# Will this change to a Trainium2 kernel pass its check?

The kernel runs 3 model parts in a row (unet, mamba780, pythia1b) on the 8 cores of one Trainium2 chip. It is written with Tile and Bass and kept as a source tree under src/, which a build step joins into one file. The check builds it, runs it in the instruction-level simulator with the race detector on, and compares the outputs with a reference. The source before the change passes.

## The change

~~~diff
--- a/src/common/consts.py
+++ b/src/common/consts.py
@@ -30,6 +30,7 @@
     g.affine_select(out=by_group, in_=by_group, compare_op=OP.not_equal, fill=1.0, base=0, pattern=[[0, 4], [-1, 4], [0, 8]], channel_multiplier=1)
     g.memset(s.identf[:], 0.0)
     diagonal(nc, s.identf[:], 128, 1.0)
+    g.memset(s.ones[:], 1.0)
     g.memset(s.mhalf[:], -0.5)
     g.memset(s.epsc[:, 0:1], 0.0)
     g.memset(s.epsc[:, 1:2], 1e-6)
@@ -49,7 +50,6 @@
 def third(k):
     nc, s = k.nc, k.s
     g = nc.gpsimd
-    g.memset(s.ones[:], 1.0)
     g.memset(s.onesf[:], 1.0)
     g.memset(s.negmask[:], 0.0)
     g.affine_select(out=s.negmask[:], in_=s.negmask[:], compare_op=OP.is_ge, fill=NEG, base=0, pattern=[[1, 128]], channel_multiplier=-1)
--- a/src/common/exchange.py
+++ b/src/common/exchange.py
@@ -1,6 +1,6 @@
 from contextlib import contextmanager
 from src.common.types import GROUP
-LOCAL = 2
+LOCAL = 3
 @contextmanager
 def opened(k, outs, pieces):
     with k.tc.collective(replica_groups=GROUP, shared_outs=outs, sems=pieces + LOCAL) as cc:
--- a/src/common/stream.py
+++ b/src/common/stream.py
@@ -6,11 +6,17 @@
         for dst, src in parts:
             k.nc.sync.dma_start(out=dst, in_=src).then_inc(k.ring[slot], 16)
         done[(k.ring[slot], 16 * len(parts))] = [tensor[:]]
-def now(k, name, loads, queue=None):
-    done, q = {}, queue or k.nc.sync
+def now(k, name, loads):
+    done = {}
     with k.tc.tile_critical(name=name, done=done):
-        for slot, tensor, parts in loads:
+        issue(k, done, loads)
+def start(k, x, vectors, weights):
+    done = {}
+    with k.tc.tile_critical(name="first_loads", done=done):
+        issue(k, done, x)
+        for slot, tensor, parts in vectors:
             for dst, src in parts:
-                q.dma_start(out=dst, in_=src).then_inc(k.ring[slot], 16)
+                k.nc.scalar.dma_start(out=dst, in_=src).then_inc(k.ring[slot], 16)
             done[(k.ring[slot], 16 * len(parts))] = [tensor[:]]
+        issue(k, done, weights, [(k.ring[slot], 16 * len(parts))])
 
--- /dev/null
+++ b/src/common/warm.py
@@ -0,0 +1,5 @@
+def warm(k, n, bank):
+    for _ in range(n):
+        m = k.nc.tensor.matmul(k.bank(bank), lhsT=k.s.ident[:], rhs=k.s.ones[:, 0:1].broadcast_to([128, 512]), start=True, stop=True)
+    m.then_inc(k.pe, 1)
+
--- a/src/loads.py
+++ b/src/loads.py
@@ -10,9 +10,10 @@
 def by_chunk(w, src):
     return [(w[:], src.rearrange("(c p) n -> p c n", p=128))]
 def start(k):
+    return [(0, k.s.xt, [(k.s.xt[:], k.i["unet_x"][:, :].rearrange("(a p) c -> p a c", p=128))])]
+def first(k):
     s, i = k.s, k.i
-    return [(0, s.xt, [(s.xt[:], i["unet_x"][:, :].rearrange("(a p) c -> p a c", p=128))]),
-            (1, s.wc1, taps(s.wc1, i["unet_w_c1"])),
+    return [(1, s.wc1, taps(s.wc1, i["unet_w_c1"])),
             (2, s.kn, [(s.kn[:], i["pythia1b_k_past"][:, 0].rearrange("b s e -> s b e"))])]
 def conv0(k):
     s, i = k.s, k.i
@@ -26,21 +27,18 @@
             (6, s.wo0, [(s.wo0[:], by_head[0])]), (7, s.wo1, [(s.wo1[:], by_head[1])])]
 def qkv(k):
     s, i = k.s, k.i
-    return [(8, s.wdt, repeated(s.wdt, i["mamba780_w_dt"][:, :])), (9, s.wu, repeated(s.wu, k.own(i["mamba780_w_u"][:, :], 384)))]
+    return [(8, s.wdt, repeated(s.wdt, i["mamba780_w_dt"][:, :])), (9, s.wu, repeated(s.wu, k.own(i["mamba780_w_u"][:, :], 384))),
+            (10, s.wbc, repeated(s.wbc, i["mamba780_w_u"][:, 3072:3328]))]
 def scores(k):
     s, i = k.s, k.i
-    return [(10, s.wbc, repeated(s.wbc, i["mamba780_w_u"][:, 3072:3328])), (11, s.wz, repeated(s.wz, i["mamba780_w_z"][:, :]))]
-def proj(k):
-    s, i = k.s, k.i
-    return [(0, s.wmo, by_chunk(s.wmo, i["mamba780_w_o"][:, :]))]
+    return [(11, s.wz, repeated(s.wz, i["mamba780_w_z"][:, :])), (3, s.pk, by_chunk(s.pk, i["pythia1b_w_k"][:, :])),
+            (4, s.pv, by_chunk(s.pv, i["pythia1b_w_v"][:, :])), (0, s.wmo, by_chunk(s.wmo, i["mamba780_w_o"][:, :]))]
 def project(k):
     s, i = k.s, k.i
-    return [(1, s.pup, by_chunk(s.pup, i["pythia1b_w_up"][:, :])), (3, s.pk, by_chunk(s.pk, i["pythia1b_w_k"][:, :]))]
+    return [(1, s.pup, by_chunk(s.pup, i["pythia1b_w_up"][:, :])), (2, s.po, by_chunk(s.po, i["pythia1b_w_o"][:, :]))]
 def tail(k):
     s, i = k.s, k.i
-    return [(4, s.pv, by_chunk(s.pv, i["pythia1b_w_v"][:, :])), (5, s.val, [(s.val[:], i["pythia1b_v_past"][:, 0].rearrange("b s e -> s b e"))])]
+    return [(5, s.val, [(s.val[:], i["pythia1b_v_past"][:, 0].rearrange("b s e -> s b e"))])]
 def down(k, first, last):
     return [(6 + n, k.s.pdown, [(k.s.pdown[:, 2 * n : 2 * n + 2, :], k.i["pythia1b_w_down"][256 * n : 256 * n + 256, :].rearrange("(c p) n -> p c n", p=128))]) for n in range(first, last)]
-def norm(k):
-    return [*down(k, 1, 4), (0, k.s.po, by_chunk(k.s.po, k.i["pythia1b_w_o"][:, :]))]
 
--- a/src/mamba/intake.py
+++ b/src/mamba/intake.py
@@ -2,27 +2,37 @@
 from src.common.types import FN, OP
 from src.mamba.config import CHUNKS, CUT, D, EPS, ORDER, OUT, T, UH
 def chunk(s, c):
-    return getattr(s, f"xf{c % 5}")[:, c // 5, :] if c < 10 else s.xe[:, c - 10, :]
+    return getattr(s, f"xf{c % 5}")[:, c // 5, :]
+def prepare(k):
+    g, s = k.nc.gpsimd, k.s
+    g.memset(s.sel5[:], 0.0)
+    g.affine_select(out=s.sel5[:], in_=s.sel5[:], compare_op=OP.not_equal, fill=1.0, base=0, pattern=[[-1, 5], [1, 128]], channel_multiplier=-5)
+    g.memset(s.u[:, :, UH - 3 : UH], 0.0)
+    g.memset(s.ones96[:], 1.0)
 def local_moves(k):
     nc, s = k.nc, k.s
-    nc.gpsimd.memset(s.u[:, :, UH - 3 : UH], 0.0)
-    nc.gpsimd.memset(s.ones96[:], 1.0)
-    for c in ORDER[0:10]:
-        n = 26 if c < 6 else 25
-        nc.sync.dma_start(out=s.xe[c // 2 : 5 * (n - 1) + c // 2 + 1 : 5, c % 2, :], in_=chunk(s, c)[0:n])
     nc.sync.dma_start(out=k.y0d[:, 1280:1536], in_=k.y0d[:, 0:256])
     mine = bass.ds(k.pid * OUT, OUT)
     nc.sync.dma_start(out=s.xres24[:], in_=k.y0d[CUT:T, mine])
     nc.sync.dma_start(out=s.xres[:], in_=k.y0d[0:T, mine].rearrange("(a p) c -> p a c", p=128))
     nc.sync.dma_start(out=k.o[0][:, :], in_=k.y0d[:, 0:1280])
+def repeat(k):
+    for n in range(2):
+        for a in range(5):
+            m = k.nc.tensor.matmul(k.bank(n, 128, T), lhsT=k.s.sel5[:, a, :], rhs=chunk(k.s, 2 * a + n)[0:26], start=a == 0, stop=a == 4)
+        m.then_inc(k.pe, 1)
 def gains(k):
     for i, c in enumerate(ORDER):
-        k.nc.vector.tensor_scalar(k.s.xg[:, c, :], chunk(k.s, c), k.s.gamf[:, c : c + 1], None, OP.mult).then_inc(k.dve, 1)
+        if c >= 10:
+            k.nc.vector.wait_ge(k.pe, i)
+        k.nc.vector.tensor_scalar(k.s.xg[:, c, :], chunk(k.s, c) if c < 10 else k.bank(c - 10, 128, T), k.s.gamf[:, c : c + 1], None, OP.mult).then_inc(k.dve, 1)
 def squares(k):
     for i, c in enumerate(ORDER):
         if i >= 4:
             k.nc.scalar.wait_ge(k.pe, i - 3)
-        k.nc.scalar.activation(k.s.sq[:, i % 4, :], chunk(k.s, c), FN.Square).then_inc(k.act, 1)
+        if c >= 10:
+            k.nc.scalar.wait_ge(k.dve, i + 1)
+        k.nc.scalar.activation(k.s.sq[:, i % 4, :], chunk(k.s, c) if c < 10 else k.bank(c - 10, 128, T), FN.Square).then_inc(k.act, 1)
 def summed(k, i):
     k.nc.tensor.wait_ge(k.act, i + 1)
     for tt in range(3):
--- a/src/mamba/plan.py
+++ b/src/mamba/plan.py
@@ -9,7 +9,7 @@
     *[(f"xf{n}", "late", 2560 + 1536 * n, (128, 2, 384), BF) for n in range(5)],
     *[(f"mgall{n}", "late", 6144 * (n % 2), (128, 8, 384), BF) for n in range(3)],
     ("xg", "act", 0, (128, 12, 384), BF),
-    ("xe", "act", 9216, (128, 2, 384), BF),
+    ("sel5", "act", 9216, (26, 5, 128), BF),
     ("act5", "act", 10752, (128, 5, 384), BF),
     ("gate", "act", 14592, (128, 3, 384), BF),
     ("rbc", "act", 16896, (128, 384), F32),
--- a/src/mamba/project.py
+++ b/src/mamba/project.py
@@ -4,9 +4,9 @@
 from src.mamba.config import CHUNKS, CUT, ORDER, T, TAIL, UH
 BANK = (4, 5, 0, 1, 4)
 CONV = (2, 7, 6, 2, 7)
-READY = (11, 12, 16, 18, 21)
+READY = (13, 14, 18, 20, 23)
 SCALED = (15, 16, 17, 18, 26)
-DONE = (19, 20, 22, 23, 25)
+DONE = (21, 22, 24, 25, 27)
 CONV_FREE = (0, 0, 0, 15, 16)
 def taps(k):
     for t in range(5):
@@ -28,6 +28,8 @@
             m = t.matmul(k.bank(CONV[n], 128, T), lhsT=s.dtap[:, n, j, :], rhs=s.u[:, n, UH - 3 + j : UH - 3 + j + T], start=j == 0, stop=j == 3)
         m.then_inc(k.pe, 1)
     for i, c in enumerate(ORDER):
+        if i == 10:
+            intake.repeat(k)
         t.wait_ge(k.dve, i + 1)
         last = [tile(0, c, i), tile(1, c, i), t.matmul(k.bank(6, 96, T), lhsT=s.wdt96[:, c, :], rhs=s.xg[:, c, :], start=i == 0, stop=i == CHUNKS - 1)]
         if i == CHUNKS - 1:
@@ -36,6 +38,7 @@
         if i:
             intake.summed(k, i - 1)
     intake.summed(k, CHUNKS - 1)
+    t.wait_ge(k.act, 12)
     whole(2)
     intake.spread(k)
     whole(3)
@@ -55,14 +58,14 @@
         v.wait_ge(k.pe, READY[n])
         v.tensor_mul(s.u[:, n, UH : UH + T], k.bank(BANK[n], 128, T), s.rbc[:]).then_inc(k.dve, 1)
     intake.gains(k)
-    intake.root(k, pe=15, dve=12)
+    intake.root(k, pe=17, dve=12)
     v.wait_ge(k.act, 13)
     v.tensor_mul(s.rem[:], k.bank(6, 96, T), s.rbc[0:96]).then_inc(k.dve, 1)
     for n in range(4):
         scaled(n)
     steps.running_sum(k, act=14, dve=18)
     scaled(4)
-    v.wait_ge(k.pe, 24)
+    v.wait_ge(k.pe, 26)
     v.tensor_tensor(s.gate24[:], k.bank(5, 128, 3 * TAIL).rearrange("p (n t) -> p n t", n=3), s.rbc[:, CUT:T].unsqueeze(1).broadcast_to([128, 3, TAIL]), OP.mult).then_inc(k.dve, 1)
 def scalar_engine(k):
     s, a = k.s, k.nc.scalar
@@ -70,7 +73,7 @@
         a.wait_ge(k.pe, DONE[n])
         a.activation(s.act5[:, n, :], k.bank(CONV[n], 128, T), FN.Silu).then_inc(k.act, 1)
     intake.squares(k)
-    a.wait_ge(k.pe, 17)
+    a.wait_ge(k.pe, 19)
     a.copy(s.rbc[:], k.bank(3, 128, T)).then_inc(k.act, 1)
     steps.positive(k, dve=14)
     for n in range(4):
@@ -80,10 +83,10 @@
     silu(4)
 def project(k, loads):
     s = k.s
-    x = [getattr(s, f"xf{n}")[:] for n in range(5)] + [s.xe[:]]
-    done = {(k.pe, 25): [s.wu[:], s.wbc[:], s.wz[:], s.wdt96[:], s.dtap[:], s.ones[:], s.identf[:], s.u[:], s.sq[:], s.rt[:], s.xg[:], *k.whole(*range(8))],
-            (k.act, 20): [*x, s.act5[:], s.gate24[:], s.dtv[:], s.sq[:], s.rbc[:], s.dtc[:], *k.whole(2, 6, 7)],
-            (k.dve, 27): [*x, s.xg[:], s.gamf[:], s.u[:], s.rem[:], s.run[:], s.parts[:], s.hi[:], s.rt[:], s.rbc[:], s.gate24[:], s.ones96[:], s.dtc[:], *k.whole(0, 4, 5, 6, 7)],
+    x = [getattr(s, f"xf{n}")[:] for n in range(5)] + [s.sel5[:]]
+    done = {(k.pe, 27): [*x, s.wu[:], s.wbc[:], s.wz[:], s.wdt96[:], s.dtap[:], s.ones[:], s.identf[:], s.u[:], s.sq[:], s.rt[:], s.xg[:], *k.whole(*range(8))],
+            (k.act, 20): [*x[:5], s.act5[:], s.gate24[:], s.dtv[:], s.sq[:], s.rbc[:], s.dtc[:], *k.whole(0, 2, 6, 7)],
+            (k.dve, 27): [*x[:5], s.xg[:], s.gamf[:], s.u[:], s.rem[:], s.run[:], s.parts[:], s.hi[:], s.rt[:], s.rbc[:], s.gate24[:], s.ones96[:], s.dtc[:], *k.whole(0, 4, 5, 6, 7)],
             (k.pool, 1): [s.rt[:], s.mhalf[:]]}
     with k.tc.tile_critical(name="mamba_project", done=done):
         stream.issue(k, done, loads, [(k.dve, 10)])
--- a/src/schedule.py
+++ b/src/schedule.py
@@ -9,8 +9,7 @@
         mamba(k)
         pythia(k)
 def unet(k):
-    stream.now(k, "first_loads", loads.start(k))
-    stream.now(k, "unet_vectors", vectors.residues(k), k.nc.scalar)
+    stream.start(k, loads.start(k), vectors.residues(k), loads.first(k))
     consts.first(k)
     consts.second(k)
     k.read_index()
@@ -30,8 +29,9 @@
     u_at.attend(k, loads.scores(k))
     steps.prepare(k)
     vectors.turn_pythia(k)
+    m_in.prepare(k)
     cache.turn_keys(k, 8, 12, (4, 5))
-    proj.output(k, loads.proj(k))
+    proj.output(k)
 def mamba(k):
     m_in.local_moves(k)
     m_pr.project(k, loads.project(k))
@@ -43,7 +43,7 @@
     ssd.gate(k, 2)
     ssd.grams(k)
 def pythia(k):
-    p_in.norm(k, loads.norm(k))
+    p_in.norm(k, loads.down(k, 1, 4))
     for a in range(2):
         ssd.pair(k, a)
         m_out.send(k, a)
--- a/src/unet/conv.py
+++ b/src/unet/conv.py
@@ -2,6 +2,7 @@
 from src.common.groupnorm import constants, scale_and_bias
 from src.common.types import FN, OP
 from src.common.vectors import UNET
+from src.common.warm import warm
 from src.unet.config import BIAS, SCALE, T, TAPS
 from src.unet.intake import pieces, silu
 ORDER = (1, 0, 2)
@@ -40,8 +41,8 @@
     h, out = pieces(k, src), pieces(k, dst)
     with exchange.opened(k, [p[:] for p in out], 5) as cc:
         used = [*constants(s), *k.whole(0, 2, 7)]
-        done = {(k.pe, 9): [w[:], *(p[:] for p in h), s.qsel[:], s.vrow_u[:], s.rsel[:], s.pb[:], *([s.ident[:], s.x0a[:], s.x0q[:], s.x0b[:]] if which else [])],
-                (k.pool, 1): used}
+        done = {(k.pe, 9): [w[:], *(p[:] for p in h), s.qsel[:], s.vrow_u[:], s.rsel[:], s.pb[:], *([s.x0a[:], s.x0q[:], s.x0b[:]] if which else [])],
+                (k.pe, 10): [s.ident[:], s.ones[:], *k.whole(6)], (k.pool, 1): used}
         if which:
             done |= {(k.dve, 12): [s.hla[:], *used], (k.act, 4): [s.hlb[:], s.x1a[:], s.x1b[:], s.pb[:], *used]}
         else:
@@ -52,6 +53,7 @@
             a.wait_ge(k.pe, 5)
             a.copy(s.pb[:], k.bank(2)).then_inc(k.act, 1)
             scale_and_bias(k, (1, k.bank(1, 128, 128), 6), (0, k.bank(0), 8), vg, vb, pe=8, dve=0, pool=0)
+            warm(k, 14, 6)
             if which:
                 a.wait_ge(k.pe, 7)
                 a.copy(s.x1b[:], k.bank(3, 32)).then_inc(k.act, 1)
--- a/src/unet/intake.py
+++ b/src/unet/intake.py
@@ -2,6 +2,7 @@
 from src.common.groupnorm import constants, scale_and_bias
 from src.common.types import FN
 from src.common.vectors import UNET, turn_residues
+from src.common.warm import warm
 from src.unet.config import BIAS, SCALE, T
 def pieces(k, which):
     return [getattr(k.s, f"h{which}{n}") for n in range(5)]
@@ -17,7 +18,7 @@
     out = pieces(k, "a")
     with exchange.opened(k, [p[:] for p in out], 5) as cc:
         used = [*constants(s), *k.whole(0, 2, 7)]
-        done = {(k.pe, 5): [s.xt[:], s.ident[:], s.vrow_u[:]], (k.act, 3): [s.x0a[:], s.x0b[:], s.x0q[:]], (k.act, 4): [s.hla[:]], (k.act, 5): [s.hlb[:], *used], (k.dve, 12): [*used, *k.whole(6)], (k.pool, 1): used}
+        done = {(k.pe, 5): [s.xt[:], s.vrow_u[:]], (k.pe, 6): [s.ident[:], s.ones[:], *k.whole(5)], (k.act, 3): [s.x0a[:], s.x0b[:], s.x0q[:]], (k.act, 4): [s.hla[:]], (k.act, 5): [s.hlb[:], *used], (k.dve, 12): [*used, *k.whole(6)], (k.pool, 1): used}
         with k.tc.tile_critical(name="unet_intake", done=done):
             for g in range(4):
                 m = t.matmul(k.bank(1, 128, 128)[32 * g : 32 * g + 32], lhsT=s.xt[:, g, 4:160:5], rhs=s.ident[:], start=True, stop=True)
@@ -34,6 +35,7 @@
                 nc.scalar.wait_ge(sem, count)
                 nc.scalar.copy(dst[:], src).then_inc(k.act, 1)
             scale_and_bias(k, (1, k.bank(1, 128, 128), 1), (0, k.bank(0), 2), UNET.index("g_r1"), UNET.index("b_r1"), pe=4, dve=0, pool=0, vectors=4)
+            warm(k, 18, 5)
             silu(k, (11, 12))
         exchange.gather(k, cc, exchange.channels(out, s.hla, s.hlb, T))
 
--- a/src/unet/plan.py
+++ b/src/unet/plan.py
@@ -31,9 +31,9 @@
     ("negm", "act", 39040, (128, 12), BF),
     ("rec", "act", 39072, (128, 12), F32),
     ("vaug", "act", 39168, (128, 4, 3, 66), BF),
-    ("y0a", "act", 33408, (128, 512), BF),
-    ("y0b", "act", 34432, (32, 512), BF),
-    ("y0tok", "act", 35456, (128, 4, 160), BF),
+    ("y0b", "w_unet", 12288, (32, 512), BF),
+    ("y0tok", "w_unet", 13312, (128, 4, 160), BF),
+    ("y0a", "w_unet", 14592, (128, 512), BF),
     ("pt0", "late", 2560, (128, 4, 512), BF),
     ("pt1", "late", 6656, (128, 4, 512), BF),
     ("mixtok0", "w_unet", 0, (128, 4, 64), BF),
--- a/src/unet/proj.py
+++ b/src/unet/proj.py
@@ -1,8 +1,8 @@
-from src.common import exchange, stream
+from src.common import exchange
 from src.common.types import OP
 from src.common.vectors import UNET
 from src.unet.config import T
-def output(k, loads):
+def output(k):
     nc, s = k.nc, k.s
     t, v, a = nc.tensor, nc.vector, nc.scalar
     steps = [(s.wos[:, i, :], s.mixs_all[:].rearrange("p r f -> p (r f)")[:, i * T : i * T + T]) for i in range(4)]
@@ -13,7 +13,6 @@
         done = {(k.pe, 2): [s.wos[:], s.wo0[:], s.wo1[:], s.mixs_all[:], s.mix0_all[:], s.mix1_all[:]], (k.pe, 5): [s.qsel[:], s.pb[:], s.ident[:]],
                 (k.dve, 1): [s.y0a[:]], (k.dve, 2): [s.y0b[:], s.x1a[:], s.x1b[:], s.uvec[:], *k.whole(0, 2)], (k.act, 3): [s.y0tok[:], s.pb[:], *k.whole(2, 4, 5)]}
         with k.tc.tile_critical(name="unet_proj", done=done):
-            stream.issue(k, done, loads, [(k.pe, 1)])
             for lo, hi in ((0, 4), (4, 12), (12, 20)):
                 for n in range(lo, hi):
                     m = t.matmul(k.bank(2)[32 * (n % 4) : 32 * (n % 4) + 32], lhsT=steps[n][0][:, 4:160:5], rhs=steps[n][1], start=n < 4, stop=n >= 16)
~~~

## Review

The change moves loads, adds a warm matmul helper, replaces tile xe by sel5 and relocates y0a, y0b and y0tok. Which files make up src?

~~~text
$ wc -l src/*
    1 src/NAME
  206 src/build.py
   33 src/common/arena.py
   71 src/common/consts.py
   25 src/common/exchange.py
   41 src/common/groupnorm.py
   26 src/common/kit.py
   15 src/common/stream.py
    8 src/common/types.py
   77 src/common/vectors.py
   45 src/loads.py
   27 src/main.py
   11 src/mamba/config.py
   41 src/mamba/intake.py
   55 src/mamba/output.py
   52 src/mamba/plan.py
   92 src/mamba/project.py
   60 src/mamba/ssd.py
   27 src/mamba/steps.py
   64 src/mamba/tail.py
   19 src/pythia/cache.py
    8 src/pythia/config.py
   94 src/pythia/heads.py
   51 src/pythia/intake.py
   35 src/pythia/output.py
   42 src/pythia/plan.py
   59 src/schedule.py
  101 src/unet/attention.py
    5 src/unet/config.py
   71 src/unet/conv.py
   38 src/unet/intake.py
   45 src/unet/plan.py
   48 src/unet/proj.py
   33 src/unet/qkv.py
 1626 total
~~~

The list shows 33 Python sources, with src/schedule.py at 59 lines giving the order of phases. In what order does src/schedule.py run the phases, so that lifetimes of moved tiles can be compared?

~~~text
$ cat -n src/schedule.py | sed -n '1,59p'
1	from src import loads
2	from src.common import consts, stream, vectors
3	from src.mamba import intake as m_in, output as m_out, project as m_pr, ssd, steps, tail as m_tail
4	from src.pythia import cache, heads, intake as p_in, output as p_out
5	from src.unet import attention as u_at, conv, intake as u_in, proj, qkv as u_qkv
6	def run(k):
7	    with k.tc.manual_schedule():
8	        unet(k)
9	        mamba(k)
10	        pythia(k)
11	def unet(k):
12	    stream.now(k, "first_loads", loads.start(k))
13	    stream.now(k, "unet_vectors", vectors.residues(k), k.nc.scalar)
14	    consts.first(k)
15	    consts.second(k)
16	    k.read_index()
17	    stream.now(k, "unet_biases", vectors.heads(k))
18	    u_in.intake(k)
19	    conv.first(k, loads.conv0(k))
20	    stream.now(k, "mamba_vectors", vectors.mamba(k))
21	    consts.third(k)
22	    vectors.turn_heads(k)
23	    cache.turn_keys(k, 0, 4, (4, 5))
24	    conv.second(k, loads.conv1(k))
25	    stream.now(k, "pythia_vectors", vectors.pythia(k))
26	    vectors.turn_mamba(k)
27	    m_pr.taps(k)
28	    cache.turn_keys(k, 4, 8, (4, 5))
29	    u_qkv.project(k, loads.qkv(k))
30	    u_at.attend(k, loads.scores(k))
31	    steps.prepare(k)
32	    vectors.turn_pythia(k)
33	    cache.turn_keys(k, 8, 12, (4, 5))
34	    proj.output(k, loads.proj(k))
35	def mamba(k):
36	    m_in.local_moves(k)
37	    m_pr.project(k, loads.project(k))
38	    m_tail.tail(k, loads.tail(k))
39	    ssd.gate(k, 0)
40	    m_out.tail(k, loads.down(k, 0, 1))
41	    p_in.receive(k)
42	    ssd.gate(k, 1)
43	    ssd.gate(k, 2)
44	    ssd.grams(k)
45	def pythia(k):
46	    p_in.norm(k, loads.norm(k))
47	    for a in range(2):
48	        ssd.pair(k, a)
49	        m_out.send(k, a)
50	    m_out.part(k, 0)
51	    ssd.pair(k, 2)
52	    m_out.send(k, 2)
53	    heads.heads(k)
54	    p_in.residual(k)
55	    p_out.down(k)
56	    m_out.part(k, 1)
57	    m_out.part(k, 2)
58	    p_out.finish(k)
59	    m_out.finish(k)
~~~

The tile placement of the unet phase lies in src/unet/plan.py at 45 lines. Which tiles share the bytes of w_unet with the moved y0a, y0b and y0tok?

~~~text
$ cat -n src/unet/plan.py | sed -n '1,45p'
1	from src.common.types import BF, F32
2	TENSORS = [
3	    ("wc1", "w_unet", 0, (128, 3, 10, 160), BF),
4	    ("wc2", "w_unet", 9600, (128, 3, 10, 160), BF),
5	    ("wqkv", "w_unet", 19200, (128, 10, 576), BF),
6	    ("wo0", "w_unet", 30720, (64, 8, 160), BF),
7	    ("wo1", "late", 0, (64, 8, 160), BF),
8	    ("wos", "w_unet", 33280, (64, 4, 160), BF),
9	    *[(f"ha{n}", "act", 2048 * n, (128, 2, 512), BF) for n in range(5)],
10	    *[(f"hb{n}", "act", 10240 + 2048 * n, (128, 2, 512), BF) for n in range(5)],
11	    ("mix0_all", "w_unet", 4096, (64, 8, 512), BF),
12	    ("mix1_all", "act", 10240, (64, 8, 512), BF),
13	    ("mixs_all", "act", 18432, (64, 8, 256), BF),
14	    ("x1a", "act", 22528, (128, 512), F32),
15	    ("x1b", "act", 24576, (32, 512), F32),
16	    ("x0a", "act", 26624, (128, 512), BF),
17	    ("x0b", "act", 27648, (32, 512), BF),
18	    ("x0q", "act", 28672, (128, 128), BF),
19	    ("hla", "act", 28928, (128, 512), BF),
20	    ("hlb", "act", 29952, (32, 512), BF),
21	    ("pb", "act", 30976, (128, 512), BF),
22	    ("qtmp", "act", 30976, (64, 256), F32),
23	    ("nrm", "act", 32000, (128, 32), F32),
24	    ("xt", "act", 32128, (128, 4, 160), BF),
25	    ("q0", "act", 33408, (65, 512), BF),
26	    ("q1", "act", 34432, (65, 512), BF),
27	    ("qs", "act", 35456, (65, 256), BF),
28	    ("k0", "act", 35968, (65, 512), BF),
29	    ("k1", "act", 36992, (65, 512), BF),
30	    ("ks", "act", 38016, (65, 512), BF),
31	    ("negm", "act", 39040, (128, 12), BF),
32	    ("rec", "act", 39072, (128, 12), F32),
33	    ("vaug", "act", 39168, (128, 4, 3, 66), BF),
34	    ("y0a", "act", 33408, (128, 512), BF),
35	    ("y0b", "act", 34432, (32, 512), BF),
36	    ("y0tok", "act", 35456, (128, 4, 160), BF),
37	    ("pt0", "late", 2560, (128, 4, 512), BF),
38	    ("pt1", "late", 6656, (128, 4, 512), BF),
39	    ("mixtok0", "w_unet", 0, (128, 4, 64), BF),
40	    ("mixtok1", "w_unet", 512, (128, 4, 64), BF),
41	    ("mixtoks", "w_unet", 1024, (128, 2, 64), BF),
42	    ("mix0", "w_unet", 1280, (64, 512), BF),
43	    ("mix1", "w_unet", 2304, (64, 512), BF),
44	    ("mixs", "w_unet", 3328, (64, 256), BF),
45	]
~~~

src/common/arena.py with 33 lines likely turns plan rows into memory. How does it place tiles?

~~~text
$ cat -n src/common/arena.py | sed -n '1,33p'
1	from types import SimpleNamespace
2	from src.common.types import BF, F32, P
3	TOTAL = 212480
4	ZONES = {
5	    "w_unet": (0, 34560),
6	    "w_mamba": (34560, 36256),
7	    "w_pythia": (70816, 77824),
8	    "late": (148640, 12288),
9	    "const": (160928, 10752),
10	    "act": (171680, 40800),
11	}
12	SIZE = {BF: 2, F32: 4}
13	def width(shape, dtype):
14	    n = SIZE[dtype]
15	    for d in shape[1:]:
16	        n *= d
17	    return n
18	def place(nc, plans):
19	    nc.alloc_sbuf_tensor("slab_head", [P, 8], F32)
20	    base = nc.sbuf_base + (-nc.sbuf_base) % 128
21	    nc.alloc_sbuf_tensor("slab", [P, (TOTAL + 128) // 4], F32)
22	    s = SimpleNamespace()
23	    for name, zone, offset, shape, dtype in (row for plan in plans for row in plan):
24	        start, size = ZONES[zone]
25	        assert offset % 32 == 0 and offset + width(shape, dtype) <= size, (name, offset, width(shape, dtype), size)
26	        setattr(s, name, nc.alloc_sbuf_tensor_at(name, list(shape), dtype, offset=base + start + offset))
27	    return s
28	def banks(nc):
29	    out = []
30	    for b in (0, 2):
31	        pair = nc.alloc_psum_tensor(f"bank{b}", [P, 1024], F32)
32	        out += [(pair, 0), (pair, 512)]
33	    return out + [(nc.alloc_psum_tensor(f"bank{b}", [P, 512], F32), 0) for b in range(4, 8)]
~~~

Those lines show w_unet at slab 0 to 34560, with mixs ending at 3840, mix0_all spanning 4096 to 12288, so y0b, y0tok, y0a at 12288, 13312, 14592 to 15616 avoid them but lie on wc2 (9600 to 19200). The change places sel5 at act 9216 to 10496 (5 times 128 times 2 bytes), while mix1_all starts at act 10240. Main open hazard: prepare now precedes proj.output. Where does src/unet/proj.py read mix1_all and write y0a, y0b and y0tok?

~~~text
$ cat -n src/unet/proj.py | sed -n '1,48p'
1	from src.common import exchange, stream
2	from src.common.types import OP
3	from src.common.vectors import UNET
4	from src.unet.config import T
5	def output(k, loads):
6	    nc, s = k.nc, k.s
7	    t, v, a = nc.tensor, nc.vector, nc.scalar
8	    steps = [(s.wos[:, i, :], s.mixs_all[:].rearrange("p r f -> p (r f)")[:, i * T : i * T + T]) for i in range(4)]
9	    steps += [(w[:, r, :], mix[:, r, :]) for w, mix in ((s.wo0, s.mix0_all), (s.wo1, s.mix1_all)) for r in range(8)]
10	    xf = [getattr(s, f"xf{n}") for n in range(5)]
11	    rows = k.y0d[:, 0:1280].rearrange("(a p) c -> p a c", p=128)
12	    with exchange.opened(k, [*(p[:] for p in xf), rows], 6) as cc:
13	        done = {(k.pe, 2): [s.wos[:], s.wo0[:], s.wo1[:], s.mixs_all[:], s.mix0_all[:], s.mix1_all[:]], (k.pe, 5): [s.qsel[:], s.pb[:], s.ident[:]],
14	                (k.dve, 1): [s.y0a[:]], (k.dve, 2): [s.y0b[:], s.x1a[:], s.x1b[:], s.uvec[:], *k.whole(0, 2)], (k.act, 3): [s.y0tok[:], s.pb[:], *k.whole(2, 4, 5)]}
15	        with k.tc.tile_critical(name="unet_proj", done=done):
16	            stream.issue(k, done, loads, [(k.pe, 1)])
17	            for lo, hi in ((0, 4), (4, 12), (12, 20)):
18	                for n in range(lo, hi):
19	                    m = t.matmul(k.bank(2)[32 * (n % 4) : 32 * (n % 4) + 32], lhsT=steps[n][0][:, 4:160:5], rhs=steps[n][1], start=n < 4, stop=n >= 16)
20	                if hi == 20:
21	                    m.then_inc(k.pe, 1)
22	                for n in range(lo, hi):
23	                    for q in range(4):
24	                        m = t.matmul(k.bank(0)[32 * q : 32 * q + 32], lhsT=steps[n][0][:, q:160:5], rhs=steps[n][1], start=n == 0, stop=n == 19)
25	            m.then_inc(k.pe, 1)
26	            a.wait_ge(k.pe, 1)
27	            a.copy(s.pb[:], k.bank(2)).then_inc(k.act, 1)
28	            t.wait_ge(k.act, 1)
29	            t.matmul(k.bank(1, 32), lhsT=s.qsel[:], rhs=s.pb[:], start=True, stop=True).then_inc(k.pe, 1)
30	            for tile, (y, x1, ps) in enumerate(((s.y0a, s.x1a, k.bank(0)), (s.y0b, s.x1b, k.bank(1, 32)))):
31	                v.wait_ge(k.pe, 2 + tile)
32	                v.scalar_tensor_tensor(y[:], ps, s.uvec[0 : ps.shape[0], UNET.index("b_o"), tile : tile + 1], x1[:], OP.add, OP.add).then_inc(k.dve, 1)
33	            t.wait_ge(k.dve, 1)
34	            for g in range(4):
35	                m = t.matmul(k.bank(4, 128, 128, g * 128), lhsT=s.y0a[:, g * 128 : g * 128 + 128], rhs=s.ident[:], start=True, stop=True)
36	            m.then_inc(k.pe, 1)
37	            t.wait_ge(k.dve, 2)
38	            for g in range(4):
39	                m = t.matmul(k.bank(5, 128, 32, 32 * g), lhsT=s.y0b[:, g * 128 : g * 128 + 128], rhs=s.ident[0:32, 0:32], start=True, stop=True)
40	            m.then_inc(k.pe, 1)
41	            tok = s.y0tok[:].rearrange("p g (m r) -> p g r m", r=5)
42	            a.wait_ge(k.pe, 4)
43	            for g in range(4):
44	                m = a.copy(tok[:, g, 0:4, :], k.bank(4, 128, 128, g * 128).rearrange("p (r m) -> p r m", r=4))
45	            m.then_inc(k.act, 1)
46	            a.wait_ge(k.pe, 5)
47	            a.copy(tok[:, :, 4, :], k.bank(5, 128, 128).rearrange("p (g m) -> p g m", g=4)).then_inc(k.act, 1)
48	        exchange.gather(k, cc, [*exchange.channels(xf, s.y0a, s.y0b, 384), (rows, s.y0tok[:], "R p a c -> S p a (R c)", None)])
~~~

This comes after prepare in the changed order. How do the libraries treat a tensor placed by alloc_sbuf_tensor_at over another one's bytes: as an error at build, a checked read, or plain data?

~~~text
$ grep -rnE 'alloc_sbuf_tensor_at|uninit|stale|another tensor|overwritten|last writer|clobber|poison' lib/concourse
(library or docs, not printed)
~~~

The hits name check_uninitialized_reads at lib/concourse/timeline_sim.py line 176 and the poison fill in bass_interp.py. How does the simulator judge a read whose bytes another named tensor wrote last?

~~~text
$ grep -rnE 'check_uninitialized_reads|[Uu]ninitialized|last written (by|through)|different (tensor|allocation|memory)|stale read|wrong tensor|not owned|overlap.*(alloc|memloc|tensor)' lib/concourse
(library or docs, not printed)
~~~

The hits point to lib/concourse/bass_interp_rust.pyi lines 453 to 465, which concern the tensor through which the bytes of a read were written. What exactly does that option demand of a read in SBUF?

~~~text
$ cat -n lib/concourse/bass_interp_rust.pyi | sed -n '440,480p'
(library or docs, not printed)
~~~

Those lines say that with the option on, as it is by default, a read raises on unwritten bytes or on another tensor's, and that the tracker works per byte, so the mix1_all overlap likely fires as a bad read unless an earlier failure stops the run. Earlier hazards: warm and its counts. Where do PE increments, waits and bank 6 stand in src/unet/conv.py?

~~~text
$ cat -n src/unet/conv.py | sed -n '1,71p'
1	from src.common import exchange, stream
2	from src.common.groupnorm import constants, scale_and_bias
3	from src.common.types import FN, OP
4	from src.common.vectors import UNET
5	from src.unet.config import BIAS, SCALE, T, TAPS
6	from src.unet.intake import pieces, silu
7	ORDER = (1, 0, 2)
8	def step(k, w, piece, r, n, tile):
9	    c, j = n // TAPS, ORDER[n % TAPS]
10	    lo, hi = max(0, 1 - j), T - max(0, j - 1)
11	    for q in range(4) if tile == 0 else ((6 * r + n) % 4,):
12	        m = k.nc.tensor.matmul(k.bank(2 * tile)[32 * q : 32 * q + 32, lo:hi], lhsT=w[:, j, 5 * c + r, 4 if tile else q : 160 : 5],
13	                               rhs=piece[:, c, lo + j - 1 : hi + j - 1], start=False, stop=6 * r + n >= (26 if tile else 29))
14	    return m
15	def tensor_engine(k, which, w, h):
16	    s, t = k.s, k.nc.tensor
17	    for q in range(4):
18	        t.matmul(k.bank(0)[32 * q : 32 * q + 32], lhsT=s.vrow_u[:, q:160:5], rhs=s.rsel[:, which : which + 1].broadcast_to([10, T]), start=True, stop=False)
19	        t.matmul(k.bank(2)[32 * q : 32 * q + 32], lhsT=s.vrow_u[:, 4:160:5], rhs=s.rsel[:, (2 if q else which) : (3 if q else which + 1)].broadcast_to([10, T]), start=True, stop=False)
20	    if which:
21	        t.matmul(k.bank(0), lhsT=s.ident[:], rhs=s.x0a[:], start=False, stop=False)
22	        t.matmul(k.bank(1, 128, 128), lhsT=s.ident[:], rhs=s.x0q[:], start=True, stop=False)
23	        t.matmul(k.bank(3, 32), lhsT=s.ident[0:32, 0:32], rhs=s.x0b[:], start=True, stop=False)
24	    for r, piece in enumerate(h):
25	        for n in range(6):
26	            m = step(k, w, piece, r, n, 1)
27	        m.then_inc(k.pe, 1)
28	        for n in range(6):
29	            if r == 4 and n == 4:
30	                t.wait_ge(k.act, 1)
31	                for g in range(4):
32	                    m = t.matmul(k.bank(1, 128, 128)[32 * g : 32 * g + 32], lhsT=s.qsel[:], rhs=s.pb[:, 128 * g : 128 * g + 128], start=not which, stop=True)
33	                m.then_inc(k.pe, 1)
34	                t.matmul(k.bank(3, 32), lhsT=s.qsel[:], rhs=s.pb[:], start=not which, stop=True).then_inc(k.pe, 1)
35	            m = step(k, w, piece, r, n, 0)
36	    m.then_inc(k.pe, 1)
37	def conv(k, which, w, src, dst, vg, vb, loads):
38	    nc, s, n = k.nc, k.s, k.s.nrm
39	    a = nc.scalar
40	    h, out = pieces(k, src), pieces(k, dst)
41	    with exchange.opened(k, [p[:] for p in out], 5) as cc:
42	        used = [*constants(s), *k.whole(0, 2, 7)]
43	        done = {(k.pe, 9): [w[:], *(p[:] for p in h), s.qsel[:], s.vrow_u[:], s.rsel[:], s.pb[:], *([s.ident[:], s.x0a[:], s.x0q[:], s.x0b[:]] if which else [])],
44	                (k.pool, 1): used}
45	        if which:
46	            done |= {(k.dve, 12): [s.hla[:], *used], (k.act, 4): [s.hlb[:], s.x1a[:], s.x1b[:], s.pb[:], *used]}
47	        else:
48	            done |= {(k.dve, 11): used, (k.act, 2): [s.hla[:]], (k.act, 3): [s.hlb[:], s.pb[:], *used]}
49	        with k.tc.tile_critical(name=f"unet_conv{which}", done=done):
50	            stream.issue(k, done, loads, [(k.pe, 4)])
51	            tensor_engine(k, which, w, h)
52	            a.wait_ge(k.pe, 5)
53	            a.copy(s.pb[:], k.bank(2)).then_inc(k.act, 1)
54	            scale_and_bias(k, (1, k.bank(1, 128, 128), 6), (0, k.bank(0), 8), vg, vb, pe=8, dve=0, pool=0)
55	            if which:
56	                a.wait_ge(k.pe, 7)
57	                a.copy(s.x1b[:], k.bank(3, 32)).then_inc(k.act, 1)
58	                a.wait_ge(k.dve, 4)
59	                a.copy(s.x1a[:], k.bank(0)).then_inc(k.act, 1)
60	                a.wait_ge(k.dve, 11)
61	                a.activation(s.hlb[:], k.bank(3, 32), FN.Identity, bias=n[0:32, BIAS + 1 : BIAS + 2], scale=n[0:32, SCALE + 1 : SCALE + 2]).then_inc(k.act, 1)
62	                nc.vector.wait_ge(k.act, 3)
63	                nc.vector.wait_ge(k.dve, 11)
64	                nc.vector.tensor_scalar(s.hla[:], k.bank(0), n[:, SCALE : SCALE + 1], n[:, BIAS : BIAS + 1], OP.mult, OP.add).then_inc(k.dve, 1)
65	            else:
66	                silu(k, (10, 11))
67	        exchange.gather(k, cc, exchange.channels(out, s.hla, s.hlb, T))
68	def first(k, loads):
69	    conv(k, 0, k.s.wc1, "a", "b", UNET.index("g_r2"), UNET.index("b_r2"), loads)
70	def second(k, loads):
71	    conv(k, 1, k.s.wc2, "b", "a", UNET.index("g_at"), UNET.index("b_at"), loads)
~~~

src/unet/conv.py gives PE 5 from line 27, 6 and 7 from lines 33 and 34, 8 from line 36; the ninth is not in that file. Warm adds one after scale_and_bias and writes bank 6. Which PE increments, banks and waits does src/common/groupnorm.py hold?

~~~text
$ cat -n src/common/groupnorm.py | sed -n '1,41p'
1	from src.common.types import OP
2	from src.unet.config import BIAS, GROUP, MG, MV, RSTD, SCALE, ST, VAR
3	def scale_and_bias(k, first, second, vg, vb, pe, dve, pool, vectors=0):
4	    nc, n, start = k.nc, k.s.nrm, dve
5	    v, t = nc.vector, nc.tensor
6	    for i, (tile, ap, ready) in enumerate((first, second)):
7	        st, mv = n[:, ST + 6 * tile : ST + 6 * tile + 6], n[:, MV + 3 * tile : MV + 3 * tile + 3]
8	        v.wait_ge(k.pe, ready)
9	        v.bn_stats(st, ap).then_inc(k.dve, 1)
10	        v.wait_ge(k.dve, dve + 3 * i + 1)
11	        v.bn_aggr(mv[:, 0:2], st).then_inc(k.dve, 1)
12	        v.wait_ge(k.dve, dve + 3 * i + 2)
13	        v.scalar_tensor_tensor(mv[:, 2:3], mv[:, 0:1], mv[:, 0:1], mv[:, 1:2], OP.mult, OP.add).then_inc(k.dve, 1)
14	    if vectors:
15	        v.wait_ge(k.pe, vectors)
16	        v.tensor_copy(k.s.uvec[:], k.bank(6, 128, 32).rearrange("p (n r) -> p r n", n=2)[:, 0:10, :]).then_inc(k.dve, 1)
17	        dve += 1
18	    parts = [(k.s.ga, n[:, MV : MV + 3 : 2]), (k.s.gb, n[:, MV + 3 : MV + 6 : 2])]
19	    t.matmul(k.bank(7, 128, 2), lhsT=k.s.identf[:], rhs=k.s.epsc[:], start=True, stop=False)
20	    for i, tile in enumerate((first[0], second[0])):
21	        t.wait_ge(k.dve, start + 3 * i + 3)
22	        m = t.matmul(k.bank(7, 128, 2), lhsT=parts[tile][0][:], rhs=parts[tile][1], start=False, stop=i == 1)
23	    m.then_inc(k.pe, 1)
24	    mean, square = n[:, GROUP : GROUP + 1], n[:, GROUP + 1 : GROUP + 2]
25	    g, b = k.s.uvec[:, vg, :], k.s.uvec[:, vb, :]
26	    v.wait_ge(k.pe, pe + 1)
27	    v.tensor_copy(n[:, GROUP : GROUP + 2], k.bank(7, 128, 2)).then_inc(k.dve, 1)
28	    v.wait_ge(k.dve, dve + 7)
29	    v.scalar_tensor_tensor(n[:, VAR : VAR + 1], mean, mean, square, OP.mult, OP.subtract, reverse1=True).then_inc(k.dve, 1)
30	    v.tensor_scalar(n[:, MG : MG + 2], g, mean, None, OP.mult).then_inc(k.dve, 1)
31	    nc.gpsimd.wait_ge(k.dve, dve + 8)
32	    nc.gpsimd.tensor_tensor(n[:, RSTD : RSTD + 1], n[:, VAR : VAR + 1], k.s.mhalf[:], OP.pow).then_inc(k.pool, 1)
33	    v.wait_ge(k.dve, dve + 9)
34	    v.wait_ge(k.pool, pool + 1)
35	    rstd = n[:, RSTD : RSTD + 1]
36	    v.tensor_scalar(n[:, SCALE : SCALE + 2], g, rstd, None, OP.mult)
37	    for tile in range(2):
38	        v.scalar_tensor_tensor(n[:, BIAS + tile : BIAS + tile + 1], n[:, MG + tile : MG + tile + 1], rstd, b[:, tile : tile + 1],
39	                               OP.mult, OP.subtract, reverse1=True).then_inc(k.dve, 1)
40	def constants(s):
41	    return [s.nrm[:], s.uvec[:], s.ga[:], s.gb[:], s.mhalf[:], s.identf[:], s.epsc[:]]
~~~

Line 23 of src/common/groupnorm.py gives the ninth PE increment, waited for at line 26 as pe plus 1, so warm's tenth comes after and no conv wait printed exceeds 9; that hazard is closed by those lines. In src/unet/intake.py, does warm on bank 5 collide with another use or count?

~~~text
$ cat -n src/unet/intake.py | sed -n '1,38p'
1	from src.common import exchange
2	from src.common.groupnorm import constants, scale_and_bias
3	from src.common.types import FN
4	from src.common.vectors import UNET, turn_residues
5	from src.unet.config import BIAS, SCALE, T
6	def pieces(k, which):
7	    return [getattr(k.s, f"h{which}{n}") for n in range(5)]
8	def silu(k, dve):
9	    s, n = k.s, k.s.nrm
10	    for tile, (dst, src) in enumerate(((s.hla, k.bank(0)), (s.hlb, k.bank(3, 32)))):
11	        rows = slice(0, src.shape[0])
12	        k.nc.scalar.wait_ge(k.dve, dve[tile])
13	        k.nc.scalar.activation(dst[:], src, FN.Silu, bias=n[rows, BIAS + tile : BIAS + tile + 1], scale=n[rows, SCALE + tile : SCALE + tile + 1]).then_inc(k.act, 1)
14	def intake(k):
15	    nc, s = k.nc, k.s
16	    t = nc.tensor
17	    out = pieces(k, "a")
18	    with exchange.opened(k, [p[:] for p in out], 5) as cc:
19	        used = [*constants(s), *k.whole(0, 2, 7)]
20	        done = {(k.pe, 5): [s.xt[:], s.ident[:], s.vrow_u[:]], (k.act, 3): [s.x0a[:], s.x0b[:], s.x0q[:]], (k.act, 4): [s.hla[:]], (k.act, 5): [s.hlb[:], *used], (k.dve, 12): [*used, *k.whole(6)], (k.pool, 1): used}
21	        with k.tc.tile_critical(name="unet_intake", done=done):
22	            for g in range(4):
23	                m = t.matmul(k.bank(1, 128, 128)[32 * g : 32 * g + 32], lhsT=s.xt[:, g, 4:160:5], rhs=s.ident[:], start=True, stop=True)
24	            m.then_inc(k.pe, 1)
25	            for g in range(4):
26	                for r in range(4):
27	                    m = t.matmul(k.bank(0, 128, 128, 128 * g)[32 * r : 32 * r + 32], lhsT=s.xt[:, g, r:160:5], rhs=s.ident[:], start=True, stop=True)
28	            m.then_inc(k.pe, 1)
29	            for g in range(4):
30	                m = t.matmul(k.bank(3, 32, 128, 128 * g), lhsT=s.xt[:, g, 4:160:5], rhs=s.ident[:], start=True, stop=True)
31	            m.then_inc(k.pe, 1)
32	            turn_residues(k).then_inc(k.pe, 1)
33	            for dst, src, sem, count in ((s.x0q, k.bank(1, 128, 128), k.dve, 1), (s.x0a, k.bank(0), k.dve, 4), (s.x0b, k.bank(3, 32), k.pe, 3)):
34	                nc.scalar.wait_ge(sem, count)
35	                nc.scalar.copy(dst[:], src).then_inc(k.act, 1)
36	            scale_and_bias(k, (1, k.bank(1, 128, 128), 1), (0, k.bank(0), 2), UNET.index("g_r1"), UNET.index("b_r1"), pe=4, dve=0, pool=0, vectors=4)
37	            silu(k, (11, 12))
38	        exchange.gather(k, cc, exchange.channels(out, s.hla, s.hlb, T))
~~~

Line 32 is the fourth PE increment, line 23 of groupnorm the fifth, warm the sixth with no printed wait above 5 and no bank 5 use in src/unet/intake.py; that is closed. Which lines in the whole of src touch mix1_all, and does any rewrite it between attend and proj.output?

~~~text
$ grep -rnE 'mix1_all|LOCAL|\bxe\b' src
src/mamba/intake.py:5:    return getattr(s, f"xf{c % 5}")[:, c // 5, :] if c < 10 else s.xe[:, c - 10, :]
src/mamba/intake.py:12:        nc.sync.dma_start(out=s.xe[c // 2 : 5 * (n - 1) + c // 2 + 1 : 5, c % 2, :], in_=chunk(s, c)[0:n])
src/mamba/project.py:83:    x = [getattr(s, f"xf{n}")[:] for n in range(5)] + [s.xe[:]]
src/mamba/plan.py:12:    ("xe", "act", 9216, (128, 2, 384), BF),
src/common/exchange.py:3:LOCAL = 2
src/common/exchange.py:6:    with k.tc.collective(replica_groups=GROUP, shared_outs=outs, sems=pieces + LOCAL) as cc:
src/common/exchange.py:11:        mine = cc.sems[n % LOCAL - LOCAL]
src/common/exchange.py:12:        if n >= LOCAL:
src/common/exchange.py:13:            cc.wait_inc(mine, left, acquire_for_writing=[moves[n - LOCAL][1]], block_collective=True)
src/common/exchange.py:15:    for n in range(max(0, len(moves) - LOCAL), len(moves)):
src/common/exchange.py:16:        cc.wait_inc(cc.sems[n % LOCAL - LOCAL], left, acquire_for_writing=[moves[n][1]], block_collective=True)
src/unet/proj.py:9:    steps += [(w[:, r, :], mix[:, r, :]) for w, mix in ((s.wo0, s.mix0_all), (s.wo1, s.mix1_all)) for r in range(8)]
src/unet/proj.py:13:        done = {(k.pe, 2): [s.wos[:], s.wo0[:], s.wo1[:], s.mixs_all[:], s.mix0_all[:], s.mix1_all[:]], (k.pe, 5): [s.qsel[:], s.pb[:], s.ident[:]],
src/unet/plan.py:12:    ("mix1_all", "act", 10240, (64, 8, 512), BF),
src/unet/attention.py:92:    with exchange.opened(k, [s.mixs_all[:], s.mix0_all[:], s.mix1_all[:]], 3) as cc:
src/unet/attention.py:101:        exchange.gather(k, cc, [(dst[:], src[:], "R p f -> S p R f", None) for dst, src in ((s.mixs_all, s.mixs), (s.mix0_all, s.mix0), (s.mix1_all, s.mix1))])
~~~

The grep over src shows mix1_all written at src/unet/attention.py line 101 and read through src/unet/proj.py line 9, with no rewrite between. So prepare's memset of sel5 lands between that gather and the matmul reads in src/unet/proj.py lines 9 to 24. Does the check report a bad read of mix1_all in unet_proj?

## Verdict

1. The change replaces xe by sel5 at act 9216 and fills it in prepare, before proj.output; xe was filled in local_moves, after proj.output (src/schedule.py 34 to 36).
2. Fires: sel5 takes 5*128*2 = 1280 bytes, so it ends at 9216+1280 = 10496. mix1_all starts at 10240 (src/unet/plan.py 12). attend gathers mix1_all (attention.py 101); prepare then writes its first 256 bytes on partitions 0 to 25; proj.py 9, 19 and 24 read them. With the option on, as by default, a read of bytes last written through another tensor raises (bass_interp_rust.pyi 461 to 463).
3. Warm: the increments are conv's tenth and intake's sixth, after the last waits (groupnorm.py 23 and 26); ones is filled first. Closed.
4. y0b, y0tok and y0a at w_unet 12288 to 15616 miss mix0_all (4096 to 12288), wo0 and wos. Closed.

Forecast: bad read.

## The check

~~~text
tile_stack_unet_mamba780_pythia1b.py: 33 modules, 1478 lines
E   concourse.bass_interp.WorkerFailure: Worker process crashed during simulation: 1 (exit code 1), 2 (exit code 1), 3 (exit code 1), 5 (exit code 1), 6 (exit code 1), 7 (exit code 1), 8 (exit code 1)
E   Worker 1 raised RuntimeError: Attempt to read data for sbuf tensor timed_kernel/mix1_all_144 (id: 58) accessed memory that's potentially conflicting with
E     - timed_kernel/sel5_192 (debug: Some(OpDebugInfo(OpDebugInfoData { op_name: None, tensorizer_id: None, filename: Some("tile_stack_unet_mamba780_pythia1b.py"), lineno: Some(1301), bass_funcname: Some("common_arena__place"), kernel_name: Some("test_tile_stack_unet_mamba780_pythia1b:timed_kernel"), 
E    [len(self.mem_ids) = 184]
E   caused by RuntimeError: in instruction I-1578: OpDebugInfo(OpDebugInfoData { op_name: None, tensorizer_id: None, filename: Some("tile_stack_unet_mamba780_pythia1b.py"), lineno: Some(1151), bass_funcname: Some("unet_proj__output"), kernel_name: Some("test_tile_stack_unet_mamba780_pythia1b:timed_kernel"), 
E   (The other workers' errors are in this exception's `raised`, and on stderr.)
1 failed
~~~

## Finding the cause

The message names mix1_all read in unet_proj after sel5 was placed on its bytes. A free 1280 bytes is needed from prepare to the end of mamba_project; w_unet 15616 to 16896 is a candidate after y0a. Which tensors in the whole of src are placed in w_unet, and where does sel5 occur?

~~~text
$ grep -rnE '"w_unet"|sel5' src
src/mamba/intake.py:8:    g.memset(s.sel5[:], 0.0)
src/mamba/intake.py:9:    g.affine_select(out=s.sel5[:], in_=s.sel5[:], compare_op=OP.not_equal, fill=1.0, base=0, pattern=[[-1, 5], [1, 128]], channel_multiplier=-5)
src/mamba/intake.py:22:            m = k.nc.tensor.matmul(k.bank(n, 128, T), lhsT=k.s.sel5[:, a, :], rhs=chunk(k.s, 2 * a + n)[0:26], start=a == 0, stop=a == 4)
src/mamba/project.py:86:    x = [getattr(s, f"xf{n}")[:] for n in range(5)] + [s.sel5[:]]
src/mamba/plan.py:12:    ("sel5", "act", 9216, (26, 5, 128), BF),
src/pythia/plan.py:3:    ("pdown", "w_unet", 0, (128, 8, 2048), BF),
src/pythia/plan.py:17:    ("hwm", "w_unet", 32768, (128, 16, 24), F32),
src/common/arena.py:5:    "w_unet": (0, 34560),
src/unet/plan.py:3:    ("wc1", "w_unet", 0, (128, 3, 10, 160), BF),
src/unet/plan.py:4:    ("wc2", "w_unet", 9600, (128, 3, 10, 160), BF),
src/unet/plan.py:5:    ("wqkv", "w_unet", 19200, (128, 10, 576), BF),
src/unet/plan.py:6:    ("wo0", "w_unet", 30720, (64, 8, 160), BF),
src/unet/plan.py:8:    ("wos", "w_unet", 33280, (64, 4, 160), BF),
src/unet/plan.py:11:    ("mix0_all", "w_unet", 4096, (64, 8, 512), BF),
src/unet/plan.py:34:    ("y0b", "w_unet", 12288, (32, 512), BF),
src/unet/plan.py:35:    ("y0tok", "w_unet", 13312, (128, 4, 160), BF),
src/unet/plan.py:36:    ("y0a", "w_unet", 14592, (128, 512), BF),
src/unet/plan.py:39:    ("mixtok0", "w_unet", 0, (128, 4, 64), BF),
src/unet/plan.py:40:    ("mixtok1", "w_unet", 512, (128, 4, 64), BF),
src/unet/plan.py:41:    ("mixtoks", "w_unet", 1024, (128, 2, 64), BF),
src/unet/plan.py:42:    ("mix0", "w_unet", 1280, (64, 512), BF),
src/unet/plan.py:43:    ("mix1", "w_unet", 2304, (64, 512), BF),
src/unet/plan.py:44:    ("mixs", "w_unet", 3328, (64, 256), BF),
~~~

wc2 covers the candidate bytes until conv.second, and pdown later. Which lines use wc2 or pdown, and do they all fall outside the span from prepare to the end of mamba_project?

~~~text
$ grep -rnE 'wc2|pdown|down\(k|hwm' src
src/pythia/intake.py:14:    used = [s.yg[:], s.lst[:], s.lmv[:], s.pn[:], s.hwa[:], s.hwm[:], s.vp[:]]
src/pythia/intake.py:36:        for n, (dst, hw, g, b) in enumerate(((s.ha, s.hwa, "g_a", "b_a"), (s.hm, s.hwm, "g_m", "b_m"))):
src/pythia/output.py:4:def down(k):
src/pythia/output.py:8:        done = {(k.pe, 1): [s.pdown[:], s.hid[:], s.po[:], s.mixk[:]], (k.dve, 1): [s.part[:], *k.whole(7)]}
src/pythia/output.py:12:                    t.matmul(k.bank(7, 128, B, B * n), lhsT=s.pdown[:, c, 128 * n : 128 * n + 128], rhs=s.hid[:, c, :], start=n == 0 and c == 0, stop=False, skip_group_check=True)
src/pythia/plan.py:3:    ("pdown", "w_unet", 0, (128, 8, 2048), BF),
src/pythia/plan.py:17:    ("hwm", "w_unet", 32768, (128, 16, 24), F32),
src/schedule.py:40:    m_out.tail(k, loads.down(k, 0, 1))
src/schedule.py:46:    p_in.norm(k, loads.down(k, 1, 4))
src/schedule.py:55:    p_out.down(k)
src/unet/plan.py:4:    ("wc2", "w_unet", 9600, (128, 3, 10, 160), BF),
src/unet/conv.py:73:    conv(k, 1, k.s.wc2, "b", "a", UNET.index("g_at"), UNET.index("b_at"), loads)
src/loads.py:20:    return [(3, s.wc2, taps(s.wc2, i["unet_w_c2"])), (2, s.pq, by_chunk(s.pq, i["pythia1b_w_q"][:, :]))]
src/loads.py:42:def down(k, first, last):
src/loads.py:43:    return [(6 + n, k.s.pdown, [(k.s.pdown[:, 2 * n : 2 * n + 2, :], k.i["pythia1b_w_down"][256 * n : 256 * n + 256, :].rearrange("(c p) n -> p c n", p=128))]) for n in range(first, last)]
~~~

wc1 ends at w_unet 9600 and wc2 at 19200, and wc2 is read in conv.second; y0a ends at 15616; pdown is loaded in m_out.tail and p_in.norm, after m_pr.project. So 15616 to 16896 looks free for sel5. Do all failing workers in check.log name the same pair of tensors?

~~~text
$ grep -rnE 'Attempt to read|timed_kernel/(sel5|u|ones96)_|warning|WARN' check.log
33:RuntimeError: Attempt to read data for sbuf tensor timed_kernel/mix1_all_144 (id: 58) accessed memory that's potentially conflicting with
53:RuntimeError: Attempt to read data for sbuf tensor timed_kernel/mix1_all_144 (id: 58) accessed memory that's potentially conflicting with
73:RuntimeError: Attempt to read data for sbuf tensor timed_kernel/mix1_all_144 (id: 58) accessed memory that's potentially conflicting with
93:RuntimeError: Attempt to read data for sbuf tensor timed_kernel/mix1_all_144 (id: 58) accessed memory that's potentially conflicting with
113:RuntimeError: Attempt to read data for sbuf tensor timed_kernel/mix1_all_144 (id: 58) accessed memory that's potentially conflicting with
133:RuntimeError: Attempt to read data for sbuf tensor timed_kernel/mix1_all_144 (id: 58) accessed memory that's potentially conflicting with
153:RuntimeError: Attempt to read data for sbuf tensor timed_kernel/mix1_all_144 (id: 58) accessed memory that's potentially conflicting with
170:E   Worker 1 raised RuntimeError: Attempt to read data for sbuf tensor timed_kernel/mix1_all_144 (id: 58) accessed memory that's potentially conflicting with
171:E     - timed_kernel/sel5_192 (debug: Some(OpDebugInfo(OpDebugInfoData { op_name: None, tensorizer_id: None, filename: Some("tile_stack_unet_mamba780_pythia1b.py"), lineno: Some(1301), bass_funcname: Some("common_arena__place"), kernel_name: Some("test_tile_stack_unet_mamba780_pyt
~~~

All eight matched read errors in check.log name mix1_all; sel5 appears in one matched line only, 171, under worker 1's error. The grep for w_unet gives no tensor over 15616 to 16896 apart from wc2 before and pdown after. Does the check pass once sel5 lies there?

The message names a read of mix1_all in unet_proj whose bytes sel5 wrote last. src/mamba/plan.py line 12 puts sel5 at act 9216; its width 5*128*2 = 1280 ends it at 10496, while mix1_all starts at act 10240 (src/unet/plan.py line 12). attend gathers mix1_all (src/unet/attention.py line 101), m_in.prepare then writes sel5 (src/mamba/intake.py lines 8 and 9), and proj.output reads mix1_all (src/unet/proj.py line 9). The line m_in.prepare(k), put before proj.output in src/schedule.py, set it off with the act 9216 row. w_unet 15616 to 16896 begins where y0a ends (14592 + 1024), lies on wc2, last read in conv.second, and on pdown, loaded after mamba_project.

~~~diff
--- a/src/mamba/plan.py
+++ b/src/mamba/plan.py
@@ -9,7 +9,7 @@
     *[(f"xf{n}", "late", 2560 + 1536 * n, (128, 2, 384), BF) for n in range(5)],
     *[(f"mgall{n}", "late", 6144 * (n % 2), (128, 8, 384), BF) for n in range(3)],
     ("xg", "act", 0, (128, 12, 384), BF),
-    ("sel5", "act", 9216, (26, 5, 128), BF),
+    ("sel5", "w_unet", 15616, (26, 5, 128), BF),
     ("act5", "act", 10752, (128, 5, 384), BF),
     ("gate", "act", 14592, (128, 3, 384), BF),
     ("rbc", "act", 16896, (128, 384), F32),
~~~

The check likely passes: mix1_all keeps the bytes of its gather, sel5 keeps its own until mamba_project ends, and the early prepare stays. The remaining risk is a fault after unet_proj that the crash hid.

~~~text
tile_stack_unet_mamba780_pythia1b.py: 33 modules, 1478 lines
Relative error of output 0 in the simulator: 3.061e-03
Relative error of output 1 in the simulator: 4.607e-03
Relative error of output 2 in the simulator: 5.397e-03
1 passed
~~~

## Why

In the changed kernel, m_in.prepare stands before proj.output in src/schedule.py and fills sel5. The changed src/mamba/plan.py places sel5 at act 9216 with 5*128*2 = 1280 bytes, so it ends at 10496, while mix1_all starts at act 10240. attend gathers mix1_all, prepare overwrites its first 256 bytes on partitions 0 to 25, and unet_proj then reads them. In the failing run, worker 1's error names mix1_all in conflict with sel5 in unet_proj; moving only sel5 to w_unet 15616, with prepare left early, passed. The old xe also overlapped mix1_all, but local_moves filled it after proj.output.

Here, bytes shared with mix1_all held where the second tensor was written after the reads in unet_proj, and failed where sel5 was written between the gather and those reads; separate bytes held with the early write.

Read before the verdict: src/schedule.py:1-59, src/unet/plan.py:1-45, src/common/arena.py:1-33, src/unet/proj.py:1-48, lib/concourse/bass_interp_rust.pyi:440-480, src/unet/conv.py:1-71, src/common/groupnorm.py:1-41, src/unet/intake.py:1-38.
